# Will this change to a Trainium2 kernel pass its check?

The kernel runs 3 model parts in a row (pe, gru, lumina) on the 8 cores of one Trainium2 chip. It is written with Tile and Bass and kept as a source tree under src/, which a build step joins into one file. The check builds it, runs it in the instruction-level simulator with the race detector on, and compares the outputs with a reference. The source before the change passes.

## The change

~~~diff
--- a/src/lumina/mod.py
+++ b/src/lumina/mod.py
@@ -4,19 +4,20 @@
 from src.lumina import config as c
 AF = mybir.ActivationFunctionType
 ALU = mybir.AluOpType
-def product(nc, a, t, k, s, stream, tk):
-    pe = nc.tensor
-    stream.need(pe, tk["cond"])
-    s.ct.up(pe.transpose(a.bank_bf(2, 12), t["lvrow"][:, :], k.ident[0:12, 0:12]))
-    s.cs.wait(pe, 1)
-    for ch in range(c.K):
-        stream.need(pe, tk["w_mod"][ch // 4])
+def turn_cond(nc, a, t, k, s, stream, tk):
+    stream.need(nc.tensor, tk["cond"])
+    s.ct.up(nc.tensor.transpose(a.bank_bf(6, 12), t["lvrow"][:, :], k.ident[0:12, 0:12]))
+def product(nc, a, t, s, stream, tk, chunks):
+    s.cs.wait(nc.tensor, 1)
+    for ch in chunks:
+        stream.need(nc.tensor, tk["w_mod"][ch // 4])
         for n in range(3):
-            last = pe.matmul(a.bank(7, c.W, rows=slice(32 * n, 32 * n + 1)), lhsT=t["condb"][:, ch : ch + 1], rhs=t["w_mod"][:, ch, c.W * n : c.W * n + c.W], start=ch == 0, stop=ch == c.K - 1)
-    s.md.up(last)
+            last = nc.tensor.matmul(a.bank(7, c.W, rows=slice(32 * n, 32 * n + 1)), lhsT=t["condb"][:, ch : ch + 1], rhs=t["w_mod"][:, ch, c.W * n : c.W * n + c.W], start=ch == 0, stop=ch == c.K - 1)
+    if ch == c.K - 1:
+        s.md.up(last)
 def silu(nc, a, t, s):
     s.ct.wait(nc.scalar, 1)
-    s.cs.up(nc.scalar.activation(t["condb"][:, :], a.bank_bf(2, 12), AF.Silu))
+    s.cs.up(nc.scalar.activation(t["condb"][:, :], a.bank_bf(6, 12), AF.Silu))
 def add_bias(nc, a, t, s, stream, tk):
     s.md.wait(nc.vector, 1)
     for n in range(3):
--- a/src/pe/attention.py
+++ b/src/pe/attention.py
@@ -17,7 +17,6 @@
     if n == 0:
         s.ro.wait(nc.tensor, 12)
         s.nq.wait(nc.tensor, 3)
-        s.fr.wait(nc.tensor, 6)
         s.ht.wait(nc.tensor, 10)
     if n == 1:
         s.t1.wait(nc.tensor, 6)
--- a/src/pe/back.py
+++ b/src/pe/back.py
@@ -4,22 +4,23 @@
 from src.pe import ln_m, load, proj
 def section(tc, a, t, k, ins, stream, tk):
     nc = tc.nc
-    s = Sems(tc, "pb", own="h2 mv fin", pe="vt ct md pj fm tr", act="vec cs", dve="xa st ag fi fo hr", pool="gm bb pp px ve rs xm")
+    s = Sems(tc, "pb", own="h2 mv fin", pe="vt ct md pj fm tr", act="vec cs", dve="xa st ag fi fo hr", pool="gm bb ve rs xm")
     done = {}
     a.used.clear()
     with tc.tile_critical(name="pe_back", done=done):
         ln_m.vectors(nc, a, t, k, s, stream, tk)
-        mod.product(nc, a, t, k, s, stream, tk)
         proj.project(nc, a, t, s, "g")
         proj.project(nc, a, t, s, "e")
+        mod.turn_cond(nc, a, t, k, s, stream, tk)
+        mod.product(nc, a, t, s, stream, tk, range(6))
         ln_m.transpose(nc, a, t, k, s, "g")
         ln_m.fold_mix(nc, a, t, k, s)
+        mod.product(nc, a, t, s, stream, tk, range(6, 12))
         ln_m.transpose(nc, a, t, k, s, "e")
         ln_m.store_vectors(nc, a, t, s)
         mod.silu(nc, a, t, s)
         for own in "ge":
             ln_m.store(nc, a, t, s, nc.scalar, own)
-        mod.add_bias(nc, a, t, s, stream, tk)
         for n in range(2):
             proj.add(nc, a, t, s, "g", n)
             ln_m.stats(nc, t, s, "g", n)
@@ -32,7 +33,7 @@
         ln_m.store(nc, a, t, s, nc.vector, "g")
         ln_m.normalize(nc, t, s, "e")
         ln_m.store(nc, a, t, s, nc.vector, "e")
-        proj.prepare(nc, t, s, stream, tk)
+        mod.add_bias(nc, a, t, s, stream, tk)
         ln_m.prepare(nc, t, s)
         for own in "ge":
             ln_m.rstd(nc, t, k, s, own)
--- a/src/pe/front.py
+++ b/src/pe/front.py
@@ -16,7 +16,7 @@
 def section(tc, a, t, k, ins, stream):
     nc = tc.nc
     s = Sems(tc, "pf", own="ws fin", pe="bm tr ct pj rt nr pv st2 po fl", act="be ht cd cs qb nq vv ex",
-             dve="vec st ag hr t1 qc ro sq nk kb cl fm rc nd", pool="ve rs fr wo")
+             dve="vec st ag hr t1 qc ro sq nk kb cl fm rc nd", pool="ve rs wo pp px")
     done = {}
     a.used.clear()
     with tc.tile_critical(name="pe_front", done=done):
@@ -25,7 +25,6 @@
         tk |= load.second(nc, t, ins, stream, tk)
         for i in range(c.TILES):
             ln_a.rstd(nc, t, k, s, i)
-        qkv.frame(nc, t, s)
         for op, i in steps(PE):
             if op == "T":
                 ln_a.transpose(nc, a, t, k, s, i)
@@ -85,6 +84,7 @@
         tk["w_down"] = load.down(nc, t, ins, stream, 1)
         tk |= l_load.modulation(nc, t, ins, stream)
         proj.fold_scale(nc, t, s, stream, tk)
+        proj.prepare(nc, t, s, stream, tk)
         close(nc, a, s, done, "dve act pe pool")
     return tk
 
--- a/src/pe/ln_m.py
+++ b/src/pe/ln_m.py
@@ -79,7 +79,6 @@
             for f in range(2):
                 scale(nc, t, s, eng, 4 * f + j, t["h2T"][:, 4 * f + j, 96:160], a.bank_bf(3 - j // 2, 64, at=128 * (j % 2) + 64 * f))
 def prepare(nc, t, s):
-    s.px.wait(nc.gpsimd, 2)
     for own in "ge":
         s.bb.up(nc.gpsimd.tensor_tensor(out=t["bb_" + own][:, :], in0=bc(t, own, 2), in1=bc(t, own, 3), op=ALU.mult))
 def residual(nc, t, s):
--- a/src/pe/load.py
+++ b/src/pe/load.py
@@ -22,9 +22,9 @@
 def own_rows(nc, t, ins, pid):
     g = ins["pe_x"][c.FIRST :, :].rearrange("(t s) d -> t s d", t=c.STEPS)
     for s in range(c.STEPS):
-        nc.sync.dma_start(out=t["xo_g"][16 * s : 16 * s + 16, :], in_=g[s, bass.ds(pid * 16, 16), :])
+        nc.scalar.dma_start(out=t["xo_g"][16 * s : 16 * s + 16, :], in_=g[s, bass.ds(pid * 16, 16), :])
     for n in range(2):
-        nc.sync.dma_start(out=t["xo_e"][64 * n : 64 * n + 64, :], in_=ins["pe_x"][bass.ds(pid * 64, 64), 512 * n : 512 * n + 512])
+        nc.scalar.dma_start(out=t["xo_e"][64 * n : 64 * n + 64, :], in_=ins["pe_x"][bass.ds(pid * 64, 64), 512 * n : 512 * n + 512])
 def second(nc, t, ins, stream, tk):
     k = {}
     for ticket in tk["w"] + tk["cs"] + tk["gb"] + tk["bqk"] + [tk["bv"]]:
--- a/src/pe/out.py
+++ b/src/pe/out.py
@@ -6,7 +6,7 @@
     return [(buf[:, :], t["y_g"][:, :], "R (t i) f -> S (t R i) f", {"t": 6})]
 def sends_e(t, buf):
     return [(buf[:, :], t["y_e"][:, :], "R (n m) f -> S (R m) (n f)", {"n": 2})]
-def store(nc, bufs, out):
-    return (nc.sync.dma_start(out=out[c.FIRST :, :], in_=bufs[0][:, :]),
-            nc.sync.dma_start(out=out[0 : c.FIRST, :], in_=bufs[1][:, :]))
+def store(nc, bufs, out, here):
+    return (nc.sync.dma_start(out=out[c.FIRST :, :], in_=bufs[0][:, :], cond=here),
+            nc.sync.dma_start(out=out[0 : c.FIRST, :], in_=bufs[1][:, :], cond=here))
 
--- a/src/pe/plan.py
+++ b/src/pe/plan.py
@@ -35,6 +35,8 @@
     "V": ("D", 14336, (128, 10, 192), BF),
     "bvrow": ("D", 18176, (1, 128), BF),
     "bvraw": ("D", 18432, (1, 128), BF),
+    "tmp_g": ("D", 4096, (96, 1024), F32),
+    "tmp_e": ("D", 25600, (128, 512), F32),
     "sq0": ("D", 25600, (128, 512), BF),
     "sq1": ("D", 26624, (128, 512), BF),
     "rope_tmp": ("D", 32768, (128, 2, 512), BF),
--- a/src/pe/proj.py
+++ b/src/pe/proj.py
@@ -6,17 +6,17 @@
     return t["bc_" + own][0 : OWN[own], j, :]
 def fold_scale(nc, t, s, stream, tk):
     s.ro.wait(nc.gpsimd, 12)
-    s.fr.wait(nc.gpsimd, 6)
     stream.need(nc.gpsimd, tk["bc"][0])
     for ch in range(c.K):
         stream.need(nc.gpsimd, tk["w_o"][ch // 4])
         s.wo.up(nc.gpsimd.tensor_tensor(out=t["w_o"][:, ch, :], in0=t["w_o"][:, ch, :], in1=t["bc_g"][:, 0, :], op=ALU.mult))
 def prepare(nc, t, s, stream, tk):
     pool = nc.gpsimd
+    s.nr.wait(pool, 6)
     for ticket in tk["bc"] + tk["bc_e"]:
         stream.need(pool, ticket)
     for own in "ge":
-        tmp, xb = t["bb_" + own][:, :], t["xb_" + own][:, :]
+        tmp, xb = t["tmp_" + own][:, :], t["xb_" + own][:, :]
         s.pp.up(pool.tensor_tensor(out=tmp, in0=bc(t, own, 0), in1=bc(t, own, 1), op=ALU.mult))
         s.pp.wait(pool, s.pp.count())
         s.px.up(pool.tensor_tensor(out=xb, in0=t["xo_" + own][:, :], in1=tmp, op=ALU.add))
@@ -33,7 +33,6 @@
         s.pj.up(last)
 def add(nc, a, t, s, own, n=0):
     s.pj.wait(nc.vector, n + 1 if own == "g" else 3)
-    s.px.wait(nc.vector, 1 if own == "g" else 2)
     rows, cols = slice(0, OWN[own]), slice(512 * n, 512 * n + 512)
     xb = t["xb_" + own][:, cols]
     s.xa.up(nc.vector.tensor_tensor(out=xb, in0=a.bank(n if own == "g" else 2, rows=rows), in1=xb, op=ALU.add))
--- a/src/pe/qkv.py
+++ b/src/pe/qkv.py
@@ -6,12 +6,11 @@
 def unit(m):
     at, n = c.GROUPS[m // 2]
     return (0 if m % 2 else 1), at, n, ("QA", "QB") if m % 2 else ("KA", "KB")
-def frame(nc, t, s):
-    s.rs.wait(nc.gpsimd, c.TILES)
-    jobs = [(name, slice(half, half + 64), 0.0) for name, half in (("QA", 64), ("QB", 0), ("KA", 64), ("KB", 0))]
-    for name, rows, value in jobs + [("KA", slice(64, 65), 1.0), ("KB", slice(0, 1), 1.0)]:
-        s.fr.wait(nc.gpsimd, s.fr.count())
-        s.fr.up(nc.gpsimd.memset(t[name][rows, :], value))
+def frame(nc, t):
+    for name, half in (("QA", 64), ("QB", 0), ("KA", 64), ("KB", 0)):
+        nc.vector.memset(t[name][half : half + 64, :], 0.0)
+    for name, row in (("KA", 64), ("KB", 0)):
+        nc.vector.memset(t[name][row : row + 1, :], 1.0)
 def duplicate(nc, t, s, stream, tk, j):
     for ticket in tk["cs"][3 * j : 3 * j + 3]:
         stream.need(nc.scalar, ticket)
@@ -88,7 +87,6 @@
         s.nk.up(nc.vector.tensor_reduce(out=t["ksm"][:, m // 2 : m // 2 + 1], in_=a.bank(2 + m % 2, n), axis=mybir.AxisListType.X, op=ALU.max))
     else:
         s.nr.wait(nc.scalar, m + 1)
-        s.fr.wait(nc.scalar, 6)
         for h, name in enumerate(names):
             row = slice(64 - 64 * h, 65 - 64 * h)
             last = nc.scalar.activation(t[name][row, at : at + n], a.bank(2 + m % 2, n, rows=row), AF.Copy, scale=-c.HEAD / 2 * MARGIN)
--- a/src/schedule.py
+++ b/src/schedule.py
@@ -9,7 +9,7 @@
 from src.lumina import out as l_out
 from src.lumina.plan import EARLY as LUMINA_EARLY
 from src.lumina.plan import PLAN as LUMINA_PLAN
-from src.pe import attention_true_max, back, front, load, mlp_section
+from src.pe import attention_true_max, back, front, load, mlp_section, qkv
 from src.pe import out as pe_out
 from src.pe.plan import PLAN as PE_PLAN
 def run(tc, ins, outs):
@@ -21,15 +21,16 @@
     a.place(LUMINA_EARLY)
     a.place(GRU_PLAN)
     a.place(LUMINA_PLAN)
+    load.own_rows(nc, t, ins, nc.scalar.partition_id())
     nc.vector.memset(t["ones"][:, :], 1.0)
     nc.vector.memset(t["V"][:, :, 64:128], 1.0)
     k.early(nc)
+    qkv.frame(nc, t)
     stream = Stream(tc)
     def before_mix():
         tk = front.section(tc, a, t, k, ins, stream)
         tc.no_sync_barrier()
         attention_true_max.again(tc, a, t, k)
-        load.own_rows(nc, t, ins, pid)
         k.late(nc)
         return tk
     tk = exchange.scatter(tc, [(t["recv_g"][:, :, :], t["send_g"][:, :, :]), (t["recv_e"][:, :, :], t["send_e"][:, :, :])], body=before_mix)
@@ -45,7 +46,7 @@
     exchange.scatter(tc, [(t["lrecv"][:, :, :, :], t["lsend"][:, :, :, :])], "R p n S i -> S p n R i")
     sections.project(tc, a, t, k, stream, tk)
     arrived = exchange.gather(tc, t["lh2_all"][:, :, :, :], t["lh2_own"][:, :, :], "R p q i -> S p R q i")
-    for store in (*pe_out.store(nc, y0, outs[0]), nc.sync.dma_start(out=outs[1][:, :], in_=y1[:, :])):
+    for store in (*pe_out.store(nc, y0, outs[0], pid == 0), nc.sync.dma_start(out=outs[1][:, :], in_=y1[:, :], cond=pid == 0)):
         order.behind(tc, store, arrived, "output stores run beside lumina's MLP, not beside its exchanges")
     sections.feed_forward(tc, a, t, k, stream, tk)
     exchange.scatter(tc, [(t["lpr"][:, u, :], t[f"lps{u}"][:, :]) for u in range(2)], "R (S i) f -> S (R i) f")
~~~

## Review

The diff regroups the modulation product in src/pe/back.py, drops the semaphores pp and px from its section, and moves add_bias later. Which order of calls does each engine get in the back section before the change, and which waits close it?

~~~text
$ cat -n src/pe/back.py | sed -n '1,70p'
1	from src.common.sems import Sems, close
2	from src.lumina import load as l_load
3	from src.lumina import mod
4	from src.pe import ln_m, load, proj
5	def section(tc, a, t, k, ins, stream, tk):
6	    nc = tc.nc
7	    s = Sems(tc, "pb", own="h2 mv fin", pe="vt ct md pj fm tr", act="vec cs", dve="xa st ag fi fo hr", pool="gm bb pp px ve rs xm")
8	    done = {}
9	    a.used.clear()
10	    with tc.tile_critical(name="pe_back", done=done):
11	        ln_m.vectors(nc, a, t, k, s, stream, tk)
12	        mod.product(nc, a, t, k, s, stream, tk)
13	        proj.project(nc, a, t, s, "g")
14	        proj.project(nc, a, t, s, "e")
15	        ln_m.transpose(nc, a, t, k, s, "g")
16	        ln_m.fold_mix(nc, a, t, k, s)
17	        ln_m.transpose(nc, a, t, k, s, "e")
18	        ln_m.store_vectors(nc, a, t, s)
19	        mod.silu(nc, a, t, s)
20	        for own in "ge":
21	            ln_m.store(nc, a, t, s, nc.scalar, own)
22	        mod.add_bias(nc, a, t, s, stream, tk)
23	        for n in range(2):
24	            proj.add(nc, a, t, s, "g", n)
25	            ln_m.stats(nc, t, s, "g", n)
26	        ln_m.aggregate(nc, t, s, "g")
27	        proj.add(nc, a, t, s, "e")
28	        ln_m.stats(nc, t, s, "e")
29	        ln_m.aggregate(nc, t, s, "e")
30	        ln_m.normalize(nc, t, s, "g")
31	        ln_m.fold_out(nc, a, t, s)
32	        ln_m.store(nc, a, t, s, nc.vector, "g")
33	        ln_m.normalize(nc, t, s, "e")
34	        ln_m.store(nc, a, t, s, nc.vector, "e")
35	        proj.prepare(nc, t, s, stream, tk)
36	        ln_m.prepare(nc, t, s)
37	        for own in "ge":
38	            ln_m.rstd(nc, t, k, s, own)
39	        s.pj.wait(nc.gpsimd, 3)
40	        s.gm.up(nc.gpsimd.memset(t["gh0"][:, :], 0.0))
41	        ln_m.residual(nc, t, s)
42	        s.md.wait(nc.sync, 1)
43	        tk["w_down"] = load.down(nc, t, ins, stream, 0) + tk["w_down"]
44	        s.pj.wait(nc.sync, 3)
45	        tk |= l_load.projections(nc, t, ins, stream)
46	        s.gm.wait(nc.sync, 1)
47	        s.bb.wait(nc.sync, 2)
48	        close(nc, a, s, done, "dve act pe pool", [(s.mv, ["modv"]), (s.h2, ["h2T", 0, 3])])
~~~

Line 42 of src/pe/back.py makes the sync queue wait for md before load.down, and line 48 closes the section with mv and h2. Both go through Sems and close, imported on line 1 from src/common/sems.py. How are semaphores numbered and counted there, and what does close wait for?

~~~text
$ cat -n src/common/sems.py | sed -n '1,70p'
1	ENGINES = {"pe": "tensor", "act": "scalar", "dve": "vector", "pool": "gpsimd"}
2	class Sem:
3	    def __init__(self, tc, name):
4	        self.sem = tc.alloc_semaphore(name)
5	        self.n = self.base = 0
6	        self.seen = {}
7	    def rebase(self):
8	        self.base = self.n
9	        return self
10	    def count(self):
11	        return self.n - self.base
12	    def up(self, inst, by=1):
13	        inst.then_inc(self.sem, by)
14	        self.n += by
15	        return self.count()
16	    def wait(self, engine, value):
17	        key = str(engine.engine)
18	        value += self.base
19	        if value > self.base and value > self.seen.get(key, 0):
20	            engine.wait_ge(self.sem, value)
21	            self.seen[key] = value
22	class Sems:
23	    banks = {}
24	    def __init__(self, tc, section, own="", **by_engine):
25	        for name in own.split():
26	            setattr(self, name, Sem(tc, f"{section}_{name}"))
27	        for engine, names in by_engine.items():
28	            bank = self.banks.setdefault((id(tc), engine), [])
29	            for i, name in enumerate(names.split()):
30	                if i == len(bank):
31	                    bank.append(Sem(tc, f"{engine}_{i}"))
32	                assert not hasattr(self, name), name
33	                setattr(self, name, bank[i].rebase())
34	def close(nc, a, s, done, engines, early=(), dram=()):
35	    for sem, names in early:
36	        done[(sem.sem, sem.n)] = a.whole(*names)
37	    for e in engines.split():
38	        s.fin.up(getattr(nc, ENGINES[e]).drain(fusable=True))
39	    done[(s.fin.sem, s.fin.n)] = a.touched(*[n for _, names in early for n in names]) + list(dram)
~~~

The hunk for src/pe/ln_m.py removes a wait on px, and the back section mixes transposes with the split product. Which banks, tiles and waits do the vectors, fold_mix, transpose and store functions use on each engine?

~~~text
$ cat -n src/pe/ln_m.py | sed -n '1,80p'
1	from concourse import mybir
2	from src.common import norm
3	from src.pe import config as c
4	from src.pe.proj import OWN, bc
5	AF = mybir.ActivationFunctionType
6	ALU = mybir.AluOpType
7	SLOT = {"g": 10, "e": 11}
8	def vectors(nc, a, t, k, s, stream, tk):
9	    for ticket in tk["vec"]:
10	        stream.need(nc.tensor, ticket)
11	    s.vt.up(nc.tensor.transpose(a.bank_bf(3, 48, at=64), t["vrow"][:, :], k.ident[0:48, 0:48]))
12	def store_vectors(nc, a, t, s):
13	    s.vt.wait(nc.scalar, 1)
14	    s.vec.up(nc.scalar.copy(t["vec"][:, :], a.bank_bf(3, 48, at=64)))
15	def mv(t, own):
16	    return t["mv"][0 : OWN[own], SLOT[own], :]
17	def rs(t, own):
18	    return t["rs"][0 : OWN[own], SLOT[own] : SLOT[own] + 1]
19	def stats(nc, t, s, own, n=0):
20	    s.xa.wait(nc.vector, n + 1 if own == "g" else 3)
21	    raw = t["raw"][0 : OWN[own], SLOT[own] - 10, 6 * n : 6 * n + 6]
22	    s.st.up(nc.vector.bn_stats(out=raw, in_=t["xb_" + own][:, 512 * n : 512 * n + 512]))
23	def aggregate(nc, t, s, own):
24	    parts = 2 if own == "g" else 1
25	    s.st.wait(nc.vector, 2 if own == "g" else 3)
26	    s.ag.up(nc.vector.bn_aggr(out=mv(t, own), in_=t["raw"][0 : OWN[own], SLOT[own] - 10, 0 : 6 * parts]))
27	    if own == "e":
28	        s.ag.wait(nc.vector, 2)
29	        s.fi.up(norm.fold_in(nc, mv(t, "e")))
30	def fold_mix(nc, a, t, k, s):
31	    s.fi.wait(nc.tensor, 1)
32	    s.fm.up(norm.fold_mix(nc, a.bank(3, 2), k.mix2, mv(t, "e")))
33	def fold_out(nc, a, t, s):
34	    s.fm.wait(nc.vector, 1)
35	    s.fo.up(nc.vector.tensor_copy(mv(t, "e"), a.bank(3, 2)))
36	    s.fo.wait(nc.vector, 1)
37	    s.fo.up(norm.fold_out(nc, mv(t, "e")))
38	def rstd(nc, t, k, s, own):
39	    if own == "g":
40	        s.ag.wait(nc.gpsimd, 1)
41	    else:
42	        s.fo.wait(nc.gpsimd, 2)
43	    s.rs.up(norm.rstd(nc, mv(t, own)[:, 1:2], rs(t, own), k.mhalf[0 : OWN[own], 0:1], c.EPS, s.ve, 1.0 if own == "g" else -1.0))
44	def normalize(nc, t, s, own):
45	    s.rs.wait(nc.vector, 1 if own == "g" else 2)
46	    s.hr.up(norm.normalize(nc, t["h2_" + own][:, :], t["xb_" + own][:, :], mv(t, own)[:, 0:1], rs(t, own)))
47	def transpose(nc, a, t, k, s, own):
48	    h = t["h2_" + own]
49	    if own == "g":
50	        s.hr.wait(nc.tensor, 1)
51	        for ch in range(c.K):
52	            ps = a.bank_bf(4 + ch // 5, 96, at=128 * (ch % 5))
53	            last = nc.tensor.transpose(ps, h[:, 128 * ch : 128 * ch + 128], k.ident[0:96, 0:96])
54	            if ch in (4, 7):
55	                s.tr.up(last)
56	    else:
57	        s.hr.wait(nc.tensor, 2)
58	        s.fo.wait(nc.tensor, 1)
59	        for j in range(4):
60	            last = nc.tensor.transpose(a.bank_bf(3 - j // 2, 128, at=128 * (j % 2)), h[:, 128 * j : 128 * j + 128], k.ident)
61	            if j % 2:
62	                s.tr.up(last)
63	def scale(nc, t, s, eng, ch, out, ps):
64	    g, b = t["vec"][:, ch : ch + 1], t["vec"][:, 8 + ch : 9 + ch]
65	    if eng is nc.scalar:
66	        s.h2.up(eng.activation(out, ps, AF.Identity, bias=b, scale=g))
67	    else:
68	        s.h2.up(eng.tensor_scalar(out, ps, g, b, ALU.mult, ALU.add))
69	def store(nc, a, t, s, eng, own):
70	    on_act = eng is nc.scalar
71	    s.vec.wait(eng, 1)
72	    if own == "g":
73	        s.tr.wait(eng, 2 if on_act else 1)
74	        for ch in range(5, 8) if on_act else range(5):
75	            scale(nc, t, s, eng, ch, t["h2T"][:, ch, 0:96], a.bank_bf(4 + ch // 5, 96, at=128 * (ch % 5)))
76	    else:
77	        s.tr.wait(eng, 4 if on_act else 3)
78	        for j in range(2, 4) if on_act else range(2):
79	            for f in range(2):
80	                scale(nc, t, s, eng, 4 * f + j, t["h2T"][:, 4 * f + j, 96:160], a.bank_bf(3 - j // 2, 64, at=128 * (j % 2) + 64 * f))
~~~

These lines show that close ties mv to modv and h2 to h2T with 0 and 3, and fin to what else was touched; src/pe/ln_m.py puts transpose g in banks 4 and 5 and leaves 6 alone. The diff moves add_bias in src/pe/back.py behind both DVE stores. What does add_bias read and raise, and where is product ordered?

~~~text
$ cat -n src/lumina/mod.py | sed -n '1,45p'
1	from concourse import mybir
2	from src.common import exchange
3	from src.common.arena import F32
4	from src.lumina import config as c
5	AF = mybir.ActivationFunctionType
6	ALU = mybir.AluOpType
7	def product(nc, a, t, k, s, stream, tk):
8	    pe = nc.tensor
9	    stream.need(pe, tk["cond"])
10	    s.ct.up(pe.transpose(a.bank_bf(2, 12), t["lvrow"][:, :], k.ident[0:12, 0:12]))
11	    s.cs.wait(pe, 1)
12	    for ch in range(c.K):
13	        stream.need(pe, tk["w_mod"][ch // 4])
14	        for n in range(3):
15	            last = pe.matmul(a.bank(7, c.W, rows=slice(32 * n, 32 * n + 1)), lhsT=t["condb"][:, ch : ch + 1], rhs=t["w_mod"][:, ch, c.W * n : c.W * n + c.W], start=ch == 0, stop=ch == c.K - 1)
16	    s.md.up(last)
17	def silu(nc, a, t, s):
18	    s.ct.wait(nc.scalar, 1)
19	    s.cs.up(nc.scalar.activation(t["condb"][:, :], a.bank_bf(2, 12), AF.Silu))
20	def add_bias(nc, a, t, s, stream, tk):
21	    s.md.wait(nc.vector, 1)
22	    for n in range(3):
23	        row = slice(32 * n, 32 * n + 1)
24	        stream.need(nc.vector, tk["b_mod"][n])
25	        s.mv.up(nc.vector.tensor_tensor(out=t["modv"][row, :], in0=a.bank(7, c.W, rows=row), in1=t["bmod"][row, :], op=ALU.add))
26	def gather(tc, t):
27	    every = tc.nc.dram_tensor("mod_all", [8, 3, c.W], F32)
28	    exchange.gather(tc, every[:, :, :], t["modv"][0:65:32, :], "R p f -> S R p f")
29	    return every[:, :, :]
30	def columns(nc, a, t, k, s, stream, ticket):
31	    stream.need(nc.tensor, ticket)
32	    s.mt.up(nc.tensor.transpose(a.bank(5, 72), t["modrow"][:, :], k.ident32[0:72, 0:72]))
33	def store_columns(nc, a, t, s):
34	    s.mt.wait(nc.vector, 1)
35	    ps = a.bank(5, 72)
36	    nc.vector.tensor_copy(t["modT"][:, :], ps)
37	    nc.vector.tensor_copy(t["modb"][:, :], ps)
38	    s.mc.up(nc.vector.tensor_scalar(t["scaleT"][:, :], ps, 1.0, None, ALU.add))
~~~

The diff adds tmp_g at 4096 and tmp_e at 25600 in region D and moves prepare into the front section. Which tiles of src/pe/plan.py share bytes with tmp_g, tmp_e, xo, xb, QA, QB, KA and KB?

~~~text
$ cat -n src/pe/plan.py | sed -n '1,80p'
1	from src.common.arena import BF, F32, I32
2	PLAN = {
3	    "x": ("A", 0, (128, 10, 1024), BF),
4	    "hT": ("A", 20480, (128, 8, 1280), BF),
5	    "wraw": ("A", 40960, (128, 3, 8, 128), BF),
6	    "wqkv": ("A", 47104, (128, 3, 8, 128), BF),
7	    "hrow0": ("A", 53248, (128, 1024), BF),
8	    "hrow1": ("A", 55296, (128, 1024), BF),
9	    "hrow2": ("D", 30720, (128, 1024), BF),
10	    "qk0": ("A", 57344, (128, 2, 1280), BF),
11	    "csrow": ("A", 62464, (128, 2, 10, 32), BF),
12	    "w_down": ("A", 0, (128, 32, 1024), BF),
13	    "w_up0": ("B", 0, (128, 8, 2048), BF),
14	    "w_up1": ("B", 32768, (128, 8, 2048), BF),
15	    "w_o": ("C", 0, (128, 8, 1024), BF),
16	    "csdup": ("D", 19456, (128, 2, 10, 128), BF),
17	    "vec": ("D", 3136, (128, 48), F32),
18	    "gain": ("D", 3328, (128, 8), F32),
19	    "bqk": ("D", 3872, (128, 2), BF),
20	    "gb_a": ("D", 3424, (128, 2, 8), BF),
21	    "mv": ("D", 3456, (128, 16, 2), F32),
22	    "rs": ("D", 3584, (128, 16), F32),
23	    "beff": ("D", 3648, (128, 4), F32),
24	    "raw": ("D", 3680, (128, 2, 12), F32),
25	    "ksm": ("D", 3776, (128, 8), F32),
26	    "fm": ("D", 3808, (128, 8), F32),
27	    "flag": ("D", 3840, (1, 1), I32),
28	    "fmx": ("D", 2912, (128, 2, 3), F32),
29	    "cosT": ("D", 4096, (128, 1280), BF),
30	    "sinT": ("D", 6656, (128, 1280), BF),
31	    "QA": ("D", 9216, (128, 1280), BF),
32	    "QB": ("D", 11776, (128, 1280), BF),
33	    "KA": ("D", 28160, (128, 1280), BF),
34	    "KB": ("D", 61440, (128, 1280), BF),
35	    "V": ("D", 14336, (128, 10, 192), BF),
36	    "bvrow": ("D", 18176, (1, 128), BF),
37	    "bvraw": ("D", 18432, (1, 128), BF),
38	    "sq0": ("D", 25600, (128, 512), BF),
39	    "sq1": ("D", 26624, (128, 512), BF),
40	    "rope_tmp": ("D", 32768, (128, 2, 512), BF),
41	    "PT": ("D", 19456, (128, 3, 1024), BF),
42	    "nmx": ("D", 27648, (128, 10, 2), BF),
43	    "rc": ("D", 30720, (128, 2, 256), F32),
44	    "cl": ("D", 32768, (128, 2, 256), F32),
45	    "send_g": ("D", 34816, (128, 8, 96), BF),
46	    "send_e": ("D", 36352, (128, 8, 64), BF),
47	    "recv_g": ("D", 37376, (128, 8, 96), BF),
48	    "recv_e": ("D", 38912, (128, 8, 64), BF),
49	    "xo_g": ("D", 39936, (96, 1024), BF),
50	    "xo_e": ("D", 41984, (128, 512), BF),
51	    "bc_g": ("D", 43008, (128, 4, 1024), BF),
52	    "bc_e": ("D", 51200, (128, 4, 512), BF),
53	    "xb_g": ("D", 55296, (96, 1024), F32),
54	    "xb_e": ("D", 59392, (128, 512), F32),
55	    "h2T": ("D", 61440, (128, 8, 160), BF),
56	    "ones": ("D", 64000, (128, 128), BF),
57	    "vrow": ("D", 64256, (48, 128), BF),
58	    "hid": ("D", 4096, (128, 32, 160), BF),
59	    "bb_g": ("D", 19456, (96, 1024), F32),
60	    "bb_e": ("D", 23552, (128, 512), F32),
61	    "h2_g": ("D", 25600, (96, 1024), BF),
62	    "h2_e": ("D", 27648, (128, 512), BF),
63	    "y_g": ("D", 28672, (96, 1024), BF),
64	    "y_e": ("D", 30720, (128, 512), BF),
65	}
~~~

add_bias reads bank 7 and bmod and raises mv on the DVE; tmp_g shares bytes with cosT and with part of sinT, tmp_e covers sq0 and sq1. Since h2 releases h2T with 0 and 3 before fin, and add_bias now follows the DVE's last h2, a later section could touch bank 7 first. Which banks are named where in src/pe?

~~~text
$ grep -rnE 'bank\(|bank_bf\(|cosT|sinT|\.ro\.|\.nr\.|close\(' src/pe
src/pe/proj.py:8:    s.ro.wait(nc.gpsimd, 12)
src/pe/proj.py:27:                last = nc.tensor.matmul(a.bank(n, rows=slice(0, 96)), lhsT=t["recv_g"][:, ch, :], rhs=t["w_o"][:, ch, 512 * n : 512 * n + 512], start=ch == 0, stop=ch == 7)
src/pe/proj.py:32:                last = nc.tensor.matmul(a.bank(2, rows=slice(64 * n, 64 * n + 64)), lhsT=t["recv_e"][:, ch, :], rhs=t["w_o"][:, ch, 512 * n : 512 * n + 512], start=ch == 0, stop=ch == 7)
src/pe/proj.py:39:    s.xa.up(nc.vector.tensor_tensor(out=xb, in0=a.bank(n if own == "g" else 2, rows=rows), in1=xb, op=ALU.add))
src/pe/mlp.py:17:    ps = a.bank(UP_BANKS[m % 4], 160)
src/pe/mlp.py:23:    s.ge.up(nc.scalar.activation(t["hid"][:, m, :], a.bank(UP_BANKS[m % 4], 160), AF.Gelu_apprx_tanh, bias=t["vec"][:, 16 + m : 17 + m]))
src/pe/mlp.py:28:        last = nc.tensor.matmul(a.bank(2 + n, rows=slice(0, 96)), lhsT=t["hid"][:, m, 0:96], rhs=t["w_down"][:, m, 512 * n : 512 * n + 512], start=i == 0, stop=i == M - 1)
src/pe/mlp.py:33:        last = nc.tensor.matmul(a.bank(6, rows=slice(64 * n, 64 * n + 64)), lhsT=t["hid"][:, m, 96:160], rhs=t["w_down"][:, m, 512 * n : 512 * n + 512], start=i == 0, stop=i == M - 1)
src/pe/mlp.py:40:    s.fy.up(nc.vector.tensor_tensor(out=tmp, in0=a.bank(2 + n if own == "g" else 6, rows=rows), in1=bc(t, own, 2)[:, cols], op=ALU.mult))
src/pe/front.py:84:        s.ro.wait(nc.sync, 12)
src/pe/front.py:88:        close(nc, a, s, done, "dve act pe pool")
src/pe/attention_true_max.py:17:                ps = a.bank(h, w)
src/pe/attention_true_max.py:23:            ps = a.bank_bf(4 + h, 128, rows=row)
src/pe/attention_true_max.py:33:                nc.tensor.matmul(a.bank(pair + h, Q, at=Q * kt), lhsT=t["K" + x][:, 128 * j : 128 * j + 128], rhs=t["Q" + x][:, q], start=True, stop=True)
src/pe/attention_true_max.py:35:        nc.scalar.activation(p, a.bank(pair, 1024), AF.Exp, scale=c.SCALE)
src/pe/attention_true_max.py:39:                nc.tensor.matmul(a.bank(bank, Q, at=Q * h), lhsT=t["V"][:, j, 64 * h : 64 * h + 128], rhs=p[:, 512 * h + Q * kt : 512 * h + Q * kt + Q],
src/pe/attention_true_max.py:43:        nc.vector.reciprocal(rc, a.bank(bank, Q, rows=head(1 - h), at=Q * h))
src/pe/attention_true_max.py:45:        attend.weigh(nc, out, cut(a.bank(bank, Q, rows=head(h), at=Q * h)), cut(rc))
src/pe/plan.py:29:    "cosT": ("D", 4096, (128, 1280), BF),
src/pe/plan.py:30:    "sinT": ("D", 6656, (128, 1280), BF),
src/pe/ln_m.py:11:    s.vt.up(nc.tensor.transpose(a.bank_bf(3, 48, at=64), t["vrow"][:, :], k.ident[0:48, 0:48]))
src/pe/ln_m.py:14:    s.vec.up(nc.scalar.copy(t["vec"][:, :], a.bank_bf(3, 48, at=64)))
src/pe/ln_m.py:32:    s.fm.up(norm.fold_mix(nc, a.bank(3, 2), k.mix2, mv(t, "e")))
src/pe/ln_m.py:35:    s.fo.up(nc.vector.tensor_copy(mv(t, "e"), a.bank(3, 2)))
src/pe/ln_m.py:52:            ps = a.bank_bf(4 + ch // 5, 96, at=128 * (ch % 5))
src/pe/ln_m.py:60:            last = nc.tensor.transpose(a.bank_bf(3 - j // 2, 128, at=128 * (j % 2)), h[:, 128 * j : 128 * j + 128], k.ident)
src/pe/ln_m.py:75:            scale(nc, t, s, eng, ch, t["h2T"][:, ch, 0:96], a.bank_bf(4 + ch // 5, 96, at=128 * (ch % 5)))
src/pe/ln_m.py:80:                scale(nc, t, s, eng, 4 * f + j, t["h2T"][:, 4 * f + j, 96:160], a.bank_bf(3 - j // 2, 64, at=128 * (j % 2) + 64 * f))
src/pe/ln_a.py:17:            pe.matmul(a.bank(1, 1, at=m), lhsT=t["wraw"][:, m, ch, :], rhs=b_a[:, ch : ch + 1], start=ch == 0, stop=ch == c.K - 1)
src/pe/ln_a.py:18:    row = a.bank(1, 128, rows=slice(0, 1), at=64)
src/pe/ln_a.py:27:        s.be.up(nc.scalar.activation(t["beff"][:, m : m + 1], a.bank(1, 1, at=m), AF.Identity, bias=t["bqk"][:, m : m + 1]))
src/pe/ln_a.py:28:    s.be.up(nc.scalar.copy(t["bvrow"][:, :], a.bank(1, 128, rows=slice(0, 1), at=64)))
src/pe/ln_a.py:58:    ps, h = a.bank_bf(i % 2), t[f"hrow{i % 3}"]
src/pe/ln_a.py:64:    ps = a.bank_bf(i % 2).rearrange("p (c r) -> p c r", c=c.K)
src/pe/attention.py:18:        s.ro.wait(nc.tensor, 12)
src/pe/attention.py:30:            last = nc.tensor.matmul(a.bank(pair + h, Q, at=Q * kt), lhsT=t["K" + x][:, 128 * j : 128 * j + 128], rhs=t["Q" + x][:, q], start=True, stop=True)
src/pe/attention.py:36:    s.ex.up(nc.scalar.activation(t["PT"][:, n % 3, :], a.bank(PAIRS[n % 3], 1024), AF.Exp, bias=t["ksm"][:, 7:8], scale=c.SCALE))
src/pe/attention.py:47:            last = nc.tensor.matmul(a.bank(2 + b % 2, Q, at=Q * h), lhsT=t["V"][:, j, 64 * h : 64 * h + 128], rhs=t["PT"][:, n % 3, 512 * h + Q * kt : 512 * h + Q * kt + Q],
src/pe/attention.py:62:        s.cl.up(v.tensor_scalar(cl[head(h)], a.bank(bank, Q, rows=head(1 - h), at=Q * h), FLOOR, None, ALU.max))
src/pe/attention.py:69:        s.nd.up(attend.weigh(nc, out, cut(a.bank(bank, Q, rows=head(h), at=Q * h)), cut(rc[head(h)])))
(61 lines in all)
~~~

Line 48 of src/pe/back.py hands h2T with 0 and 3 out early, and the section list in the diff puts mlp_section beside back in src/pe. src/schedule.py sets the order of sections, own_rows and stores. What runs before and after the front and back sections, and from where does pid come?

~~~text
$ cat -n src/schedule.py | sed -n '1,60p'
1	from src.common import exchange, order
2	from src.common.arena import BF, Arena
3	from src.common.consts import Consts
4	from src.common.stream import Stream
5	from src.gru import out as gru_out
6	from src.gru import section as gru_section
7	from src.gru.plan import PLAN as GRU_PLAN
8	from src.lumina import mod, sections
9	from src.lumina import out as l_out
10	from src.lumina.plan import EARLY as LUMINA_EARLY
11	from src.lumina.plan import PLAN as LUMINA_PLAN
12	from src.pe import attention_true_max, back, front, load, mlp_section
13	from src.pe import out as pe_out
14	from src.pe.plan import PLAN as PE_PLAN
15	def run(tc, ins, outs):
16	    nc = tc.nc
17	    pid = nc.sync.partition_id()
18	    a = Arena(nc)
19	    k = Consts(tc, a)
20	    t = a.place(PE_PLAN)
21	    a.place(LUMINA_EARLY)
22	    a.place(GRU_PLAN)
23	    a.place(LUMINA_PLAN)
24	    nc.vector.memset(t["ones"][:, :], 1.0)
25	    nc.vector.memset(t["V"][:, :, 64:128], 1.0)
26	    k.early(nc)
27	    stream = Stream(tc)
28	    def before_mix():
29	        tk = front.section(tc, a, t, k, ins, stream)
30	        tc.no_sync_barrier()
31	        attention_true_max.again(tc, a, t, k)
32	        load.own_rows(nc, t, ins, pid)
33	        k.late(nc)
34	        return tk
35	    tk = exchange.scatter(tc, [(t["recv_g"][:, :, :], t["send_g"][:, :, :]), (t["recv_e"][:, :, :], t["send_e"][:, :, :])], body=before_mix)
36	    back.section(tc, a, t, k, ins, stream, tk)
37	    every = mod.gather(tc, t)
38	    mlp_section.section(tc, a, t, k, ins, stream, tk, every)
39	    y0, y1 = pe_out.buffers(nc), gru_out.buffer(nc)
40	    exchange.publish(tc, pe_out.sends_g(t, y0[0]), [y0[0][:, :]])
41	    exchange.gather(tc, t["hn_all"][:, :, :, :], t["hn_own"][:, :, :], "R p q i -> S p R q i", hold=True,
42	                    body=lambda: gru_section.section(tc, a, t, k, ins, stream, tk, every))
43	    exchange.publish(tc, pe_out.sends_e(t, y0[1]) + gru_out.sends(t, y1), [y0[1][:, :], y1[:, :]])
44	    sections.attend(tc, a, t, k, stream, tk)
45	    exchange.scatter(tc, [(t["lrecv"][:, :, :, :], t["lsend"][:, :, :, :])], "R p n S i -> S p n R i")
46	    sections.project(tc, a, t, k, stream, tk)
47	    arrived = exchange.gather(tc, t["lh2_all"][:, :, :, :], t["lh2_own"][:, :, :], "R p q i -> S p R q i")
48	    for store in (*pe_out.store(nc, y0, outs[0]), nc.sync.dma_start(out=outs[1][:, :], in_=y1[:, :])):
49	        order.behind(tc, store, arrived, "output stores run beside lumina's MLP, not beside its exchanges")
50	    sections.feed_forward(tc, a, t, k, stream, tk)
51	    exchange.scatter(tc, [(t["lpr"][:, u, :], t[f"lps{u}"][:, :]) for u in range(2)], "R (S i) f -> S (R i) f")
52	    sections.finish(tc, a, t, k)
53	    l_out.send(tc, t)
54	    l_out.store(nc, t, outs[2])
~~~

src/schedule.py line 17 takes pid from the sync engine, line 32 loads own_rows between front and back, and lines 36 to 38 run back, gather of modv, then mlp_section. Lines 17 and 23 of src/pe/mlp.py take their banks from UP_BANKS. Which tiles from 39936 up in region D, and which of the modulation tiles and gh0, share bytes?

~~~text
$ grep -rnE '"D", (39|[45][0-9]|6[0-5])[0-9]{3}, |"(lvrow|condb|w_mod|bmod|modv|gh0)": |^EARLY|UP_BANKS =|^(K|W|TILES|GROUPS) =|s\.(ro|nr)\.up|rs\.wait|\.used|def (whole|touched|bank|bank_bf)' src
src/pe/config.py:2:TILES = ROWS // 128
src/pe/config.py:3:K = D // 128
src/pe/config.py:9:GROUPS = ((0, 256), (256, 512), (768, 512))
src/pe/mlp.py:7:UP_BANKS = (6, 7, 0, 1)
src/pe/front.py:21:    a.used.clear()
src/pe/plan.py:34:    "KB": ("D", 61440, (128, 1280), BF),
src/pe/plan.py:49:    "xo_g": ("D", 39936, (96, 1024), BF),
src/pe/plan.py:50:    "xo_e": ("D", 41984, (128, 512), BF),
src/pe/plan.py:51:    "bc_g": ("D", 43008, (128, 4, 1024), BF),
src/pe/plan.py:52:    "bc_e": ("D", 51200, (128, 4, 512), BF),
src/pe/plan.py:53:    "xb_g": ("D", 55296, (96, 1024), F32),
src/pe/plan.py:54:    "xb_e": ("D", 59392, (128, 512), F32),
src/pe/plan.py:55:    "h2T": ("D", 61440, (128, 8, 160), BF),
src/pe/plan.py:56:    "ones": ("D", 64000, (128, 128), BF),
src/pe/plan.py:57:    "vrow": ("D", 64256, (48, 128), BF),
src/pe/ln_m.py:45:    s.rs.wait(nc.vector, 1 if own == "g" else 2)
src/pe/ln_a.py:51:    s.rs.wait(nc.vector, i + 1)
src/pe/mlp_section.py:11:    a.used.clear()
src/pe/back.py:9:    a.used.clear()
src/pe/qkv.py:10:    s.rs.wait(nc.gpsimd, c.TILES)
src/pe/qkv.py:65:        s.ro.up(nc.vector.tensor_tensor(out=t[name][rows, cols], in0=q[rows], in1=tmp[rows], op=ALU.add))
src/pe/qkv.py:83:    s.nr.up(last)
src/gru/section.py:13:    a.used.clear()
src/gru/config.py:3:K = D // 128
src/gru/plan.py:11:    "gsel": ("D", 39808, (96, 6, 32), BF),
src/gru/plan.py:12:    "gdrz": ("D", 55296, (96, 1536), BF),
src/gru/plan.py:14:    "gh": ("D", 40960, (128, 192), F32),
src/gru/plan.py:15:    "gh0": ("D", 41728, (128, 192), BF),
src/gru/plan.py:16:    "gzh": ("D", 42112, (128, 192), BF),
src/gru/plan.py:17:    "gon": ("D", 42496, (128, 192), BF),
src/gru/plan.py:18:    "ghT": ("D", 43008, (128, 6, 6, 32), BF),
src/gru/plan.py:19:    "gr": ("D", 45312, (128, 192), F32),
src/gru/plan.py:20:    "gz": ("D", 46080, (128, 192), F32),
src/gru/plan.py:21:    "gt": ("D", 49152, (128, 192), F32),
src/gru/plan.py:22:    "gn": ("D", 49920, (128, 192), F32),
src/gru/plan.py:23:    "glast": ("D", 50688, (128, 6, 32), BF),
src/gru/plan.py:24:    "gb_o": ("D", 51200, (64, 768), BF),
src/gru/plan.py:25:    "gom": ("D", 54272, (128, 192), F32),
src/gru/plan.py:26:    "gyp": ("D", 61440, (64, 768), BF),
src/gru/plan.py:27:    "gxl": ("D", 62976, (128, 384), BF),
(69 lines in all)
~~~

The earlier lines showed src/pe/mlp.py taking its banks from UP_BANKS at line 17, and writing bank 6 at line 33; close in src/common/sems.py lets readers of h2T go ahead of fin. Which banks does UP_BANKS name, and what does the tensor engine wait for before its first write into each of them?

~~~text
$ cat -n src/pe/mlp.py | sed -n '1,60p'
1	from concourse import mybir
2	from src.pe import config as c
3	from src.pe.proj import OWN, bc
4	AF = mybir.ActivationFunctionType
5	ALU = mybir.AluOpType
6	M = c.HIDDEN // 128
7	UP_BANKS = (6, 7, 0, 1)
8	LATE = 16
9	ORDER = tuple(range(LATE, M)) + tuple(range(LATE))
10	def up(nc, a, t, s, stream, tk, m):
11	    pe = nc.tensor
12	    half, at = m // 16, 128 * (m % 16)
13	    if m % 16 == 0:
14	        for ticket in tk["w_up", half]:
15	            stream.need(pe, ticket)
16	    s.ge.wait(pe, m - 3)
17	    ps = a.bank(UP_BANKS[m % 4], 160)
18	    for ch in range(c.K):
19	        last = pe.matmul(ps, lhsT=t[f"w_up{half}"][:, ch, at : at + 128], rhs=t["h2T"][:, ch, :], start=ch == 0, stop=ch == c.K - 1)
20	    s.up.up(last)
21	def gelu(nc, a, t, s, m):
22	    s.up.wait(nc.scalar, m + 1)
23	    s.ge.up(nc.scalar.activation(t["hid"][:, m, :], a.bank(UP_BANKS[m % 4], 160), AF.Gelu_apprx_tanh, bias=t["vec"][:, 16 + m : 17 + m]))
24	def down_g(nc, a, t, s, stream, tk, n):
25	    for i, m in enumerate(ORDER):
26	        s.ge.wait(nc.tensor, m + 1)
27	        stream.need(nc.tensor, tk["w_down"][m // 4])
28	        last = nc.tensor.matmul(a.bank(2 + n, rows=slice(0, 96)), lhsT=t["hid"][:, m, 0:96], rhs=t["w_down"][:, m, 512 * n : 512 * n + 512], start=i == 0, stop=i == M - 1)
29	    s.dn.up(last)
30	def down_e(nc, a, t, i):
31	    m = ORDER[i]
32	    for n in range(2):
33	        last = nc.tensor.matmul(a.bank(6, rows=slice(64 * n, 64 * n + 64)), lhsT=t["hid"][:, m, 96:160], rhs=t["w_down"][:, m, 512 * n : 512 * n + 512], start=i == 0, stop=i == M - 1)
34	    return last
35	def finish(nc, a, t, s, own, n=0):
36	    rows, cols = slice(0, OWN[own]), slice(512 * n, 512 * n + 512)
37	    if own == "g":
38	        s.dn.wait(nc.vector, n + 1)
39	    tmp = t["bb_" + own][:, cols]
40	    s.fy.up(nc.vector.tensor_tensor(out=tmp, in0=a.bank(2 + n if own == "g" else 6, rows=rows), in1=bc(t, own, 2)[:, cols], op=ALU.mult))
41	    s.fy.wait(nc.vector, s.fy.count())
42	    s.y.up(nc.vector.tensor_tensor(out=t["y_" + own][:, cols], in0=t["xb_" + own][:, cols], in1=tmp, op=ALU.add))
~~~

src/pe/mlp.py line 7 puts m = 0 and m = 1 into banks 6 and 7, and line 16 waits for nothing within the section before them; of the modulation tiles, those lines did not show the place. Does a.bank in the arena imported by src/schedule.py enter used, and what are 0 and 3 in whole?

~~~text
$ cat -n src/common/arena.py | sed -n '1,70p'
1	from concourse import mybir
2	BF = mybir.dt.bfloat16
3	F32 = mybir.dt.float32
4	I32 = mybir.dt.int32
5	SIZE = {BF: 2, F32: 4, I32: 4}
6	REGIONS = {"A": (0, 65536), "B": (65536, 65536), "C": (131072, 16384), "D": (147456, 65344)}
7	TOTAL = 212800
8	BANK = 512
9	class Tensors(dict):
10	    def __init__(self, used):
11	        super().__init__()
12	        self.used = used
13	    def __getitem__(self, name):
14	        self.used.add(name)
15	        return super().__getitem__(name)
16	class Arena:
17	    def __init__(self, nc):
18	        self.nc = nc
19	        base = -(-nc.sbuf_base // 32) * 32
20	        self.slab = nc.alloc_sbuf_tensor("arena_slab", [128, TOTAL], mybir.dt.uint8)
21	        self.base = base
22	        self.pairs = [nc.alloc_psum_tensor(f"banks{2 * i}{2 * i + 1}", [128, 2 * BANK], F32) for i in range(4)]
23	        self.used = set()
24	        self.t = Tensors(self.used)
25	    def place(self, plan):
26	        for name, (region, offset, shape, dtype) in plan.items():
27	            start, room = REGIONS[region]
28	            size = SIZE[dtype]
29	            for n in shape[1:]:
30	                size *= n
31	            assert offset % 32 == 0 and offset + size <= room, (name, offset, size, room)
32	            assert name not in self.t, name
33	            self.t[name] = self.nc.alloc_sbuf_tensor_at(name, list(shape), dtype, offset=self.base + start + offset)
34	        return self.t
35	    def bank(self, i, cols=BANK, rows=slice(0, 128), at=0):
36	        start = BANK * (i % 2) + at
37	        assert start + cols <= 2 * BANK
38	        self.used.add(i // 2)
39	        return self.pairs[i // 2][rows, start : start + cols]
40	    def bank_bf(self, i, cols=2 * BANK, rows=slice(0, 128), at=0):
41	        return self.bank(i, cols // 2, rows, at // 2).bitcast(BF)
42	    def whole(self, *names):
43	        out = []
44	        for n in names:
45	            x = self.pairs[n] if isinstance(n, int) else dict.__getitem__(self.t, n)
46	            out.append(x[tuple(slice(None) for _ in x.shape)])
47	        return out
48	    def touched(self, *but):
49	        names = [n for n in self.used if n not in but]
50	        return self.whole(*sorted(names, key=str))
~~~

The grep named src/pe/mlp_section.py line 11 as the place that clears used again, and src/schedule.py line 38 runs it after mod.gather. Which call stands ahead of mlp.up on the tensor engine there?

~~~text
$ cat -n src/pe/mlp_section.py | sed -n '1,60p'
1	from src.common.sems import Sems, close
2	from src.gru import drive
3	from src.gru import load as gru_load
4	from src.lumina import fold, mod, tables
5	from src.lumina import load as l_load
6	from src.pe import mlp
7	def section(tc, a, t, k, ins, stream, tk, every):
8	    nc = tc.nc
9	    s = Sems(tc, "pm", own="ge y fin", pe="mt gt bt lt up dn", act="ld", dve="mc bs lf lw lc fy se")
10	    done = {}
11	    a.used.clear()
12	    with tc.tile_critical(name="pe_mlp", done=done):
13	        tk |= gru_load.small(nc, t, ins, stream)
14	        row = stream.load(nc.sync, t["modrow"][:, :], every.rearrange("r o (c p) -> (r o c) p", p=128))
15	        s.up.wait(nc.sync, mlp.M // 2)
16	        tk |= gru_load.w_in(nc, t, ins, stream)
17	        s.up.wait(nc.sync, mlp.M)
18	        tk |= gru_load.weights(nc, t, ins, stream)
19	        s.lw.wait(nc.sync, 1)
20	        s.bt.wait(nc.sync, 1)
21	        tk |= l_load.mlp_down(nc, t, ins, stream)
22	        for m in range(mlp.M):
23	            mlp.up(nc, a, t, s, stream, tk, m)
24	            if m == 16:
25	                tables.transpose(nc, a, t, k, s)
26	                fold.head_vectors(nc, a, t, k, s, stream, tk)
27	                mod.columns(nc, a, t, k, s, stream, row)
28	            if m == 20:
29	                fold.biases(nc, a, t, s, stream, tk)
30	        for n in range(2):
31	            mlp.down_g(nc, a, t, s, stream, tk, n)
32	        for m in range(mlp.M):
33	            mlp.gelu(nc, a, t, s, m)
34	            if m == 8:
35	                tables.duplicate(nc, t, s, stream, tk)
36	        tables.store(nc, a, t, s)
37	        mod.store_columns(nc, a, t, s)
38	        fold.store(nc, a, t, s)
39	        fold.projections(nc, t, s, stream, tk)
40	        drive.selectors(nc, t, k, s)
41	        for n in range(2):
42	            mlp.finish(nc, a, t, s, "g", n)
43	        close(nc, a, s, done, "dve act pe", [(s.ge, ["hid", 0, 3]), (s.y, ["y_g"])], [every])
~~~

src/common/arena.py lines 22 and 45 show 0 and 3 are PSUM pairs, and line 38 that pair 3 holds banks 6 and 7; src/pe/mlp_section.py lines 22 and 23 put mlp.up first on the tensor engine. Do waits of a tile_critical fall on its whole entry or on each access to a tile named in done?

~~~text
$ grep -rnE 'tile_critical|done=|`done`|critical section|critical block' docs
(library or docs, not printed)
~~~

That per-access waits apply with done= is likely, not read. Pair 3 then leaves on h2 while add_bias still reads bank 7. Still open: EARLY placement, rope reads of cosT, cond on stores. Does the check report a data race there?

## Verdict

1. The change moves add_bias behind the DVE's last ln_m.store, splits product, moves the bc product into the front section and makes output stores conditional.
2. add_bias reads bank 7 (src/lumina/mod.py 25) and raises mv. src/common/arena.py 38 records pairs, so 3 in src/pe/back.py 48 is banks 6 and 7; close releases pair 3 at the final h2, and touched leaves it out of fin (src/common/sems.py 34-39).
3. Before, add_bias stood ahead of the DVE's h2 increments, so the final h2 implied that bank 7 had been read. Now it follows them, and mv guards modv alone.
4. In src/pe/mlp_section.py 22-23 mlp.up comes first on the tensor engine; UP_BANKS puts m = 1 in bank 7, and the ge wait is void for m below 4 (src/pe/mlp.py 7, 16-19). Its write waits for h2, likely not for mv or fin: a write against an unordered read.
5. No cycle appears in the back section: silu needs ct after the projections, and md precedes transpose e. vec is copied before cs, so bank 3 is safe. Bank 6 is free of transposes g (banks 4, 5).
6. gh0 (41728) overlaps xo_g and xo_e, whose reader prepare runs earlier, in the front section, which closes with pool.
7. Open: reads of cosT and sinT under tmp_g, sq0 and sq1 under tmp_e, modulation tiles' places, cond on stores. Step 4 weighs most: data race.

Forecast: data race.

## The check

~~~text
tile_stack_pe_gru_lumina.py: 46 modules, 2040 lines
E   concourse.bass_interp.WorkerRaceCondition: Worker process crashed during simulation: 1 (exit code 1), 2 (exit code 1), 3 (exit code 1), 4 (exit code 1), 5 (exit code 1), 6 (exit code 1), 7 (exit code 1), 8 (exit code 1)
E   Worker 1 raised bass_rust.PsumBankConflict: PSUM bank conflict (core 0): PE WRITE(banks67) and the earlier DVE READ(banks67) both use PSUM bank 7, partitions 0-31, and nothing orders them: the earlier instruction is DVE instruction #169 and engine PE is only synchronized with DVE instructions through #168. Two engines may not access one 2048-byte PSUM bank within the same 32-partition quadrant at the same time, reads included and whether or not their bytes overlap (here partitions 0-0 on DVE and 0-127 on PE): the bank is one single-ported RAM per partition and the hardware does not arbitrate. On trn2 the NEFF runs to completion and NRT reports TRAINIUM_NC_ERROR_TYPE_PSUM_COLLISION (NRT_EXEC_COMPLETED_WITH_ERR, code 1004), a colliding read can return corrupted data and a colliding Activation or DVE write is mostly dropped; measured for every pairing of a PE write, an Activation read or write and a DVE read or write in one block, clean across quadrants and across banks. Order the two with a semaphore wait, or put them on different banks. (neuron-cc's scheduler fences such pairs, in
E   Prior Instruction I-2016 : DVE TensorTensor wait:S[load_SP_7]>=64 out=[dt.float32@timed_kernel/modv_173_set:[[384, 1], [1, 384]]] in=[dt.float32@banks67_set+512:[[1024, 1], [1, 384]], dt.bfloat16@timed_kernel/bmod_174_set:[[384, 1], [1, 384]]] op=AluOpType.add  update:S[pb_mv]++1 layer=timed_kernel
E   Current Instruction I-2142 :  PE Matmult out=[dt.float32@banks67_set+512:[[1024, 128], [1, 160]]] in=[dt.bfloat16@timed_kernel/h2T_162_set:[[1280, 128], [1, 160]], dt.bfloat16@timed_kernel/w_up0_118_set+128:[[16384, 128], [1, 128]]] start_tensor_calc=True stop_tensor_calc=False tile_size=(128, 128) tile_position=(0, 0)  layer=timed_kernel
E   Prior READ AP: PhysicalAccessPattern(ap=[[1024, 1], [1, 384]], offset=512, dtype=dt.float32, dynamic_ap_info=None, memref='banks67', memsetref='banks67_set', shape_register=None, bass_ap=None)
E   Current WRITE AP: PhysicalAccessPattern(ap=[[1024, 128], [1, 160]], offset=512, dtype=dt.float32, dynamic_ap_info=None, memref='banks67', memsetref='banks67_set', shape_register=None, bass_ap=None)
E   Prior Instruction Traceback:
E     File "test_sim_stack_pe_gru_lumina.py", line 1161, in test_tile_stack_pe_gru_lumina
E       _rtest()
E     File "test_sim_stack_pe_gru_lumina.py", line 867, in test_tile_stack_pe_gru_lumina
E       _ret = tile_stack_pe_gru_lumina_kernel(tc, ins, outs)
E     File "src/main.py:8, in tile_stack_pe_gru_lumina_kernel
E       schedule__run(tc, ins, outs)
E     File "src/schedule.py:37, in schedule__run
E       pe_back__section(tc, a, t, k, ins, stream, tk)
E     File "src/pe/back.py:36, in pe_back__section
E       lumina_mod__add_bias(nc, a, t, s, stream, tk)
E     File "src/lumina/mod.py:26, in lumina_mod__add_bias
E       s.mv.up(nc.vector.tensor_tensor(out=t["modv"][row, :], in0=a.bank(7, lumina_config__W, rows=row), in1=t["bmod"][row, :], op=lumina_mod__ALU.add))
E   Current Instruction Traceback:
E     File "test_sim_stack_pe_gru_lumina.py", line 1161, in test_tile_stack_pe_gru_lumina
E       _rtest()
E     File "test_sim_stack_pe_gru_lumina.py", line 867, in test_tile_stack_pe_gru_lumina
E       _ret = tile_stack_pe_gru_lumina_kernel(tc, ins, outs)
E     File "src/main.py:8, in tile_stack_pe_gru_lumina_kernel
E       schedule__run(tc, ins, outs)
E     File "src/schedule.py:39, in schedule__run
E       pe_mlp_section__section(tc, a, t, k, ins, stream, tk, every)
E     File "src/pe/mlp_section.py:23, in pe_mlp_section__section
E       pe_mlp__up(nc, a, t, s, stream, tk, m)
E     File "src/pe/mlp.py:19, in pe_mlp__up
E       last = pe.matmul(ps, lhsT=t[f"w_up{half}"][:, ch, at : at + 128], rhs=t["h2T"][:, ch, :], start=ch == 0, stop=ch == pe_config__K - 1)
E   (The other workers' errors are in this exception's `raised`, and on stderr.)
1 failed
~~~

## Finding the cause

The check confirmed the bank 7 race: PE's matmul from src/pe/mlp.py line 19 against the DVE read in add_bias, with PE synchronized through DVE #168 and the reader being #169. Line 147 of the Tile page allows a tile under several keys, finished when all are reached. Do other workers in check.log raise anything else?

~~~text
$ grep -rnE 'raised bass_rust|PSUM bank conflict|Race|nothing orders|Warning|warning' check.log
446:E   concourse.bass_interp.WorkerRaceCondition: Worker process crashed during simulation: 1 (exit code 1), 2 (exit code 1), 3 (exit code 1), 4 (exit code 1), 5 (exit code 1), 6 (exit code 1), 7 (exit code 1), 8 (exit code 1)
447:E   Worker 1 raised bass_rust.PsumBankConflict: PSUM bank conflict (core 0): PE WRITE(banks67) and the earlier DVE READ(banks67) both use PSUM bank 7, partitions 0-31, and nothing orders them: the earlier instruction is DVE instruction #169 and engine PE is only synchronized with DVE instructions through #168. Two 
~~~

src/pe/back.py line 48 was read before the change, and the traceback now puts add_bias at line 36. The early list could name pair 3 under mv too, which add_bias raises three times. How does the close line stand in the changed file, and is add_bias traced before it?

~~~text
$ cat -n src/pe/back.py | sed -n '8,52p'
8	    done = {}
9	    a.used.clear()
10	    with tc.tile_critical(name="pe_back", done=done):
11	        ln_m.vectors(nc, a, t, k, s, stream, tk)
12	        proj.project(nc, a, t, s, "g")
13	        proj.project(nc, a, t, s, "e")
14	        mod.turn_cond(nc, a, t, k, s, stream, tk)
15	        mod.product(nc, a, t, s, stream, tk, range(6))
16	        ln_m.transpose(nc, a, t, k, s, "g")
17	        ln_m.fold_mix(nc, a, t, k, s)
18	        mod.product(nc, a, t, s, stream, tk, range(6, 12))
19	        ln_m.transpose(nc, a, t, k, s, "e")
20	        ln_m.store_vectors(nc, a, t, s)
21	        mod.silu(nc, a, t, s)
22	        for own in "ge":
23	            ln_m.store(nc, a, t, s, nc.scalar, own)
24	        for n in range(2):
25	            proj.add(nc, a, t, s, "g", n)
26	            ln_m.stats(nc, t, s, "g", n)
27	        ln_m.aggregate(nc, t, s, "g")
28	        proj.add(nc, a, t, s, "e")
29	        ln_m.stats(nc, t, s, "e")
30	        ln_m.aggregate(nc, t, s, "e")
31	        ln_m.normalize(nc, t, s, "g")
32	        ln_m.fold_out(nc, a, t, s)
33	        ln_m.store(nc, a, t, s, nc.vector, "g")
34	        ln_m.normalize(nc, t, s, "e")
35	        ln_m.store(nc, a, t, s, nc.vector, "e")
36	        mod.add_bias(nc, a, t, s, stream, tk)
37	        ln_m.prepare(nc, t, s)
38	        for own in "ge":
39	            ln_m.rstd(nc, t, k, s, own)
40	        s.pj.wait(nc.gpsimd, 3)
41	        s.gm.up(nc.gpsimd.memset(t["gh0"][:, :], 0.0))
42	        ln_m.residual(nc, t, s)
43	        s.md.wait(nc.sync, 1)
44	        tk["w_down"] = load.down(nc, t, ins, stream, 0) + tk["w_down"]
45	        s.pj.wait(nc.sync, 3)
46	        tk |= l_load.projections(nc, t, ins, stream)
47	        s.gm.wait(nc.sync, 1)
48	        s.bb.wait(nc.sync, 2)
49	        close(nc, a, s, done, "dve act pe pool", [(s.mv, ["modv"]), (s.h2, ["h2T", 0, 3])])
~~~

The lines shown from check.log print the bank 7 conflict for worker 1 (core 0) alone; all 8 workers are listed as crashed, the errors of the other seven are not printed, and no other kind appears in those lines. The changed src/pe/back.py traces add_bias at line 36, before close at line 49, so mv has its full count there. Does naming pair 3 under mv as well order mlp.up behind add_bias?

The message names PE's matmul from src/pe/mlp.py line 19 writing bank 7 while the DVE's add_bias (src/lumina/mod.py line 26) reads it, with PE synchronized through DVE #168 and the reader at #169. In src/pe/back.py line 49 close hands out pair 3, banks 6 and 7, at the final h2 alone, and the call of touched on line 39 of src/common/sems.py (defined in src/common/arena.py) excludes it from fin. The change moved add_bias from ahead of the DVE's stores to line 36, behind the last of their h2 increments. The final h2 therefore no longer shows that bank 7 was read, and mv, which add_bias raises once per row, covered only modv. mlp.up for m = 1 writes bank 7 without waiting for mv.

~~~diff
--- a/src/pe/back.py
+++ b/src/pe/back.py
@@ -46,5 +46,5 @@
         tk |= l_load.projections(nc, t, ins, stream)
         s.gm.wait(nc.sync, 1)
         s.bb.wait(nc.sync, 2)
-        close(nc, a, s, done, "dve act pe pool", [(s.mv, ["modv"]), (s.h2, ["h2T", 0, 3])])
+        close(nc, a, s, done, "dve act pe pool", [(s.mv, ["modv", 3]), (s.h2, ["h2T", 0, 3])])
 
~~~

Pair 3 becomes free once both mv and h2 have reached their counts, so the matmul into bank 7 follows the three reads of add_bias and the conflict should go away. The check likely passes; the places left open in the front section and the conditional stores are the remaining risk.

~~~text
tile_stack_pe_gru_lumina.py: 46 modules, 2040 lines
Relative error of output 0 in the simulator: 3.132e-03
Relative error of output 1 in the simulator: 4.552e-03
Relative error of output 2 in the simulator: 4.995e-03
1 passed
~~~

## Why

In src/pe/back.py, close listed PSUM pair 3, which holds banks 6 and 7, under h2 alone, and its call of touched left the pair out of fin. The change moved add_bias behind the DVE's last h2 increment, so the final h2 no longer showed that bank 7 had been read, and mv covered only modv. The check failed with PsumBankConflict: nothing ordered PE's matmul from mlp.up into bank 7 behind add_bias's read, DVE instruction #169, as PE was synchronized only through #168. With pair 3 listed under mv as well, the only edit, the check passed.

Pair 3 under h2 alone held while add_bias stood ahead of the DVE's h2 increments and failed once it stood behind them; with pair 3 under mv too, the later place held.

Read before the verdict: src/pe/back.py:1-70, src/common/sems.py:1-70, src/pe/ln_m.py:1-80, src/lumina/mod.py:1-45, src/pe/plan.py:1-80, src/schedule.py:1-60, src/pe/mlp.py:1-60, src/common/arena.py:1-70, src/pe/mlp_section.py:1-60.
